# Will this change to a Trainium2 kernel pass its check?

The kernel runs 3 model parts in a row (gptneo, yuan, nllbd) on the 8 cores of one Trainium2 chip. It is written with Tile and Bass and kept as a source tree under src/, which a build step joins into one file. The check builds it, runs it in the instruction-level simulator with the race detector on, and compares the outputs with a reference. The source before the change passes.

## The change

~~~diff
--- a/src/nllbd/prepare.py
+++ b/src/nllbd/prepare.py
@@ -18,6 +18,7 @@
         pe.wait_ge(sem[RING_NAMES[load % RING]], 16 * (load // RING + 1))
     pe.wait_ge(sem["n_gb"], 6)
     pe.wait_ge(sem["y_mix"], 2)
+    pe.wait_ge(sem["n_meme"], 4)
     pe.wait_ge(sem["n_rowa"], i)
     pe.wait_ge(sem["n_rowv"], i)
     b = first(WIDTHS, BIAS[site])
--- a/src/nllbd/residual.py
+++ b/src/nllbd/residual.py
@@ -9,7 +9,7 @@
     pe, act, dve = nc.tensor, nc.scalar, nc.vector
     acc, load, at = mem["n_y"], (W_O, W_CO)[i], first(WIDTHS, ("nllbd_b_o", "nllbd_b_co")[i])
     pe.wait_ge(sem["n_xc"], 2 * i)
-    pe.wait_ge(sem["n_meme"], 5)
+    pe.wait_ge(sem["n_meme"], 4 + i)
     products.row(core, acc, mem["brow"][0:1, at : at + 128])
     pe.wait_ge(sem["n_x"], i)
     products.add(core, acc, [mem["y1_own"][:, 0:128]] if i == 0 else [mem["n_x_bf"], mem["n_x_lo"]])
--- a/src/nllbd/sources.py
+++ b/src/nllbd/sources.py
@@ -27,6 +27,7 @@
     pe, act, mem, sem = core.nc.tensor, core.nc.scalar, core.mem, core.sem
     pe.wait_ge(sem[RING_NAMES[W_CV % RING]], 16 * (W_CV // RING + 1))
     pe.wait_ge(sem["n_meme"], 4)
+    pe.wait_ge(sem["n_xc"], 2)
     at = first(WIDTHS, "nllbd_b_cv")
     for c in range(3):
         for r in range(8):
--- a/src/schedule.py
+++ b/src/schedule.py
@@ -42,15 +42,13 @@
     scores.new(core)
     rotary.expand(core, 1)
     softmax.run(core, 0)
-    scores.cached(core, 1, range(16))
+    scores.cached(core, 1, range(32))
     softmax.new_value(core, 0)
-    sources.flip(core)
-    scores.cached(core, 1, range(16, 32))
-    sources.keys(core)
-    sources.values(core)
     values.run(core, 0, range(2))
     softmax.run(core, 1)
     values.close(core, 0)
+    sources.flip(core)
+    sources.keys(core)
     softmax.new_value(core, 1)
     values.run(core, 1, range(4))
     values.close(core, 1)
@@ -75,7 +73,8 @@
     norms.send(core, 1, mem["n_x"], mem["n_x_bf"])
     residual.keep(core, 0)
     stream.issue(core, core.nc.scalar, nllbd.late(core, "c"), nllbd.W_CO)
-    warm.run(core, 8, "n_pt0", w)
+    sources.values(core)
+    warm.run(core, 2, "n_pt0", w)
     norms.project(core, 1)
     output.send(core)
     queries.run(core, 1)
~~~

## Review

The change moves sources.flip, sources.keys and sources.values in src/schedule.py and alters waits on n_meme and n_xc. What is the full order of calls in src/schedule.py around the moved lines?

~~~text
$ cat -n src/schedule.py | sed -n '1,80p'
1	from src.common import consts, exchange, stream, vectors, warm
2	from src.gptneo import down, norm, reduce, up
3	from src.gptneo import plan as gptneo
4	from src.nllbd import attend, ffn, prepare, queries, residual, sources
5	from src.nllbd import norm as norms
6	from src.nllbd import plan as nllbd
7	from src.nllbd import reduce as total
8	from src.yuan import keys, output, project, rotary, scores, softmax, values
9	from src.yuan import plan as yuan
10	SEMS = consts.NAMES + stream.RING_NAMES + vectors.NAMES + gptneo.SEMS + yuan.SEMS + nllbd.SEMS
11	REMOTE = nllbd.REMOTE
12	SLOTS = exchange.SLOTS + gptneo.SLOTS + yuan.SLOTS + nllbd.SLOTS
13	def run(core):
14	    gptneo.load_input(core)
15	    vectors.load(core)
16	    yuan.load_gain(core)
17	    mem, sync = core.mem, core.nc.sync
18	    stream.issue(core, sync, gptneo.stream(core), gptneo.UP)
19	    stream.issue(core, sync, yuan.stream(core, sync.partition_id(), nllbd.sources(core), nllbd.projections(core)), gptneo.END)
20	    consts.build(core)
21	    norm.run(core)
22	    pid = core.nc.gpsimd.partition_id()
23	    gptneo.own_input(core, pid)
24	    vectors.own_gains(core, pid)
25	    consts.build_late(core)
26	    up.run(core)
27	    vectors.spread_turns(core)
28	    down.run(core)
29	    reduce.send_parts(core)
30	    keys.transpose(core, range(0, 8))
31	    reduce.run(core)
32	    output.residual(core, pid)
33	    keys.transpose(core, range(8, 16))
34	    warm.run(core, 16, "y_sc0", mem["y_k0"][:, 0, :])
35	    project.run(core)
36	    rotary.turn(core)
37	    rotary.flip(core)
38	    prepare.columns(core)
39	    for n in range(16, 32):
40	        scores.cached(core, 0, [2 * n - 32, 2 * n - 31])
41	        keys.transpose(core, [n])
42	    scores.new(core)
43	    rotary.expand(core, 1)
44	    softmax.run(core, 0)
45	    scores.cached(core, 1, range(16))
46	    softmax.new_value(core, 0)
47	    sources.flip(core)
48	    scores.cached(core, 1, range(16, 32))
49	    sources.keys(core)
50	    sources.values(core)
51	    values.run(core, 0, range(2))
52	    softmax.run(core, 1)
53	    values.close(core, 0)
54	    softmax.new_value(core, 1)
55	    values.run(core, 1, range(4))
56	    values.close(core, 1)
57	    values.send(core)
58	    prepare.rows(core, 0)
59	    warm.run(core, 5, "warm", core.mem["y_v1"][:, 0, :])
60	    output.run(core, 0)
61	    norms.send(core, 0, core.mem["y1_own"][:, 0:128], core.mem["y1_own"][:, 0:128])
62	def decode(core):
63	    mem = core.mem
64	    w = mem["n_w_qkv"].rearrange("p r n -> p (r n)")[:, 0:512]
65	    stream.issue(core, core.nc.scalar, nllbd.late(core, "a"), nllbd.W_O)
66	    warm.run(core, 8, "n_rowp", w)
67	    norms.project(core, 0)
68	    total.clear(core)
69	    queries.run(core, 0)
70	    attend.run(core, 0)
71	    prepare.rows(core, 1)
72	    output.run(core, 1)
73	    warm.run(core, 2, "n_pt0", w)
74	    residual.add(core, 0)
75	    norms.send(core, 1, mem["n_x"], mem["n_x_bf"])
76	    residual.keep(core, 0)
77	    stream.issue(core, core.nc.scalar, nllbd.late(core, "c"), nllbd.W_CO)
78	    warm.run(core, 8, "n_pt0", w)
79	    norms.project(core, 1)
80	    output.send(core)
~~~

The three functions moved by the change live in src/nllbd/sources.py. Which engines, tiles and semaphores do flip, keys and values use there?

~~~text
$ cat -n src/nllbd/sources.py | sed -n '1,80p'
1	from src.common.stream import RING, RING_NAMES
2	from src.common.vectors import WIDTHS, first
3	from src.nllbd.plan import MEM, W_CK, W_CV
4	def flip(core):
5	    pe, act, mem, sem = core.nc.tensor, core.nc.scalar, core.mem, core.sem
6	    pe.wait_ge(sem[RING_NAMES[MEM % RING]], 16 * (MEM // RING + 1))
7	    pe.wait_ge(sem["y_kta"], 11)
8	    pe.wait_ge(sem["y_ktv"], 21)
9	    act.wait_ge(sem["y_sc"], 32)
10	    for c in range(3):
11	        for r in range(8):
12	            x = pe.transpose(mem[f"n_memp{c}"][:, r, :], mem["n_mem"][:, c, r::8], mem["ident"])
13	        x.then_inc(sem["n_mem"], 1)
14	        act.wait_ge(sem["n_mem"], c + 1)
15	        act.copy(mem["n_memT"][:, :, c, :], mem[f"n_memp{c}"]).then_inc(sem["n_meme"], 1)
16	def keys(core):
17	    pe, act, mem, sem = core.nc.tensor, core.nc.scalar, core.mem, core.sem
18	    pe.wait_ge(sem[RING_NAMES[W_CK % RING]], 16 * (W_CK // RING + 1))
19	    pe.wait_ge(sem["n_meme"], 3)
20	    for r in range(8):
21	        pe.matmul(mem["n_memk"], mem["n_w_ck"][:, r, :], mem["n_memT"][:, r].rearrange("p c t -> p (c t)"), start=r == 0, stop=False)
22	    at = first(WIDTHS, "nllbd_b_ck")
23	    pe.matmul(mem["n_memk"], mem["brow"][0:1, at : at + 128], mem["ones"][0:1, 0:1].to_broadcast([1, 384]), start=False, stop=True).then_inc(sem["n_mem"], 1)
24	    act.wait_ge(sem["n_mem"], 4)
25	    act.copy(mem["n_ckT"], mem["n_memk"]).then_inc(sem["n_meme"], 1)
26	def values(core):
27	    pe, act, mem, sem = core.nc.tensor, core.nc.scalar, core.mem, core.sem
28	    pe.wait_ge(sem[RING_NAMES[W_CV % RING]], 16 * (W_CV // RING + 1))
29	    pe.wait_ge(sem["n_meme"], 4)
30	    at = first(WIDTHS, "nllbd_b_cv")
31	    for c in range(3):
32	        for r in range(8):
33	            pe.matmul(mem["n_memv"][:, c, :], mem["n_memT"][:, r, c, :], mem["n_w_cv"][:, r, :], start=c == 0 and r == 0, stop=False, skip_group_check=True)
34	        x = pe.matmul(mem["n_memv"][:, c, :], mem["ones"][0:1, :], mem["brow"][0:1, at : at + 128], start=False, stop=True, skip_group_check=True)
35	    x.then_inc(sem["n_mem"], 1)
36	    act.wait_ge(sem["n_mem"], 5)
37	    act.copy(mem["n_cv"], mem["n_memv"]).then_inc(sem["n_meme"], 1)
~~~

src/schedule.py lines 47 to 50 run flip, keys and values inside the yuan phase; sources.py uses n_memp0 to n_memp2, n_memk, n_memv, n_memT, n_ckT, n_cv and counters n_mem and n_meme. Where are these tiles placed, and who else waits on them?

~~~text
$ grep -rnE 'n_mem|n_ckT|n_cv|n_w_cv|n_w_ck' src
src/nllbd/sources.py:12:            x = pe.transpose(mem[f"n_memp{c}"][:, r, :], mem["n_mem"][:, c, r::8], mem["ident"])
src/nllbd/sources.py:13:        x.then_inc(sem["n_mem"], 1)
src/nllbd/sources.py:14:        act.wait_ge(sem["n_mem"], c + 1)
src/nllbd/sources.py:15:        act.copy(mem["n_memT"][:, :, c, :], mem[f"n_memp{c}"]).then_inc(sem["n_meme"], 1)
src/nllbd/sources.py:19:    pe.wait_ge(sem["n_meme"], 3)
src/nllbd/sources.py:21:        pe.matmul(mem["n_memk"], mem["n_w_ck"][:, r, :], mem["n_memT"][:, r].rearrange("p c t -> p (c t)"), start=r == 0, stop=False)
src/nllbd/sources.py:23:    pe.matmul(mem["n_memk"], mem["brow"][0:1, at : at + 128], mem["ones"][0:1, 0:1].to_broadcast([1, 384]), start=False, stop=True).then_inc(sem["n_mem"], 1)
src/nllbd/sources.py:24:    act.wait_ge(sem["n_mem"], 4)
src/nllbd/sources.py:25:    act.copy(mem["n_ckT"], mem["n_memk"]).then_inc(sem["n_meme"], 1)
src/nllbd/sources.py:29:    pe.wait_ge(sem["n_meme"], 4)
src/nllbd/sources.py:33:            pe.matmul(mem["n_memv"][:, c, :], mem["n_memT"][:, r, c, :], mem["n_w_cv"][:, r, :], start=c == 0 and r == 0, stop=False, skip_group_check=True)
src/nllbd/sources.py:34:        x = pe.matmul(mem["n_memv"][:, c, :], mem["ones"][0:1, :], mem["brow"][0:1, at : at + 128], start=False, stop=True, skip_group_check=True)
src/nllbd/sources.py:35:    x.then_inc(sem["n_mem"], 1)
src/nllbd/sources.py:36:    act.wait_ge(sem["n_mem"], 5)
src/nllbd/sources.py:37:    act.copy(mem["n_cv"], mem["n_memv"]).then_inc(sem["n_meme"], 1)
src/nllbd/plan.py:4:SEMS = ["n_gb", "n_rows", "n_rowa", "n_rowv", "n_mem", "n_meme", "n_pay", "n_payt", "n_paye", "n_stat", "n_u", "n_post"]
src/nllbd/plan.py:16:    return [(core.mem["n_mem"], core.ins["nllbd_mem"][:, :].rearrange("(c p) d -> p c d", p=128), [("y_qkv", 2)]), *w]
src/nllbd/attend.py:8:    n, kT, small = 128 * BLOCKS[i], mem[("n_kT", "n_ckT")[i]], mem["small"]
src/nllbd/attend.py:9:    value = (lambda c: mem["n_out"][:, 256:384]) if i == 0 else (lambda c: mem["n_cv"][:, c, :])
src/nllbd/attend.py:12:        pe.wait_ge(sem["n_meme"], 5)
src/nllbd/residual.py:12:    pe.wait_ge(sem["n_meme"], 5)
src/common/arena.py:19:    "n_memT": (R4 + 22 * KB, (8, 3, 128), BF),
src/common/arena.py:49:    "n_mem": (R8, (3, 1024), BF),
src/common/arena.py:73:    "n_ckT": (R4 + 29 * KB, (384,), BF),
src/common/arena.py:74:    "n_cv": (R4 + 30 * KB, (3, 128), BF),
src/common/arena.py:126:    **{f"n_memp{c}": ((4, 5, 7)[c], (8, 128), BF) for c in range(3)},
src/common/arena.py:127:    "n_memk": (5, (384,), F32),
src/common/arena.py:128:    "n_memv": (7, (3, 128), F32),
~~~

The grep showed n_memp0 to n_memp2 in banks 4, 5, 7, n_memk in bank 5, n_memv in bank 7, n_memT at R4 + 22 KB and n_cv at R4 + 30 KB in src/common/arena.py. Which other tiles share those bytes?

~~~text
$ cat -n src/common/arena.py | sed -n '1,80p'
1	from src.common.types import BF, F32
2	KB = 1024
3	R1, R2, R3, R4, R5, R6, R7, R8 = (k * KB for k in (0, 32, 64, 88, 120, 152, 160, 162))
4	TOP = 206 * KB
5	REGIONS = {
6	    "g_w_up": (R1, (16, 1024), BF),
7	    "g_w_down": (R2, (8, 2048), BF),
8	    "y_k0": (R4, (32, 512), BF),
9	    "y_w_qkv": (R3, (3, 16, 256), BF),
10	    "y_k1": (R1, (32, 512), BF),
11	    "y_v0": (R2, (32, 512), BF),
12	    "y_v1": (R5, (32, 512), BF),
13	    "y_w_o0": (R8 + 26 * KB, (16, 128), BF),
14	    "y_w_o1": (R3, (16, 128), BF),
15	    "n_w_qkv": (R3 + 8 * KB, (8, 384), BF),
16	    **{f"n_w_{n}": (R3 + k * KB, (8, 128), BF) for n, k in (("o", 14), ("ck", 16), ("cv", 18), ("cq", 20), ("co", 22))},
17	    "n_w_up": (R4, (8, 512), BF),
18	    "n_w_down": (R4 + 8 * KB, (4, 1024), BF),
19	    "n_memT": (R4 + 22 * KB, (8, 3, 128), BF),
20	    "y_qx": (R6, (32, 128), BF),
21	    "y_px": (R7, (2, 32, 4, 4), BF),
22	}
23	GPTNEO = {
24	    "g_x": (R8, (2048,), BF),
25	    "g_xn": (R8 + 4 * KB, (2048,), BF),
26	    "g_hT": (R8 + 8 * KB, (16, 128), BF),
27	    "g_hidT": (R8 + 12 * KB, (8, 128), BF),
28	    "g_part": (R8 + 14 * KB, (8, 256), BF),
29	    "g_got": (R8 + 18 * KB, (8, 256), BF),
30	}
31	YUAN = {
32	    "y_y0T": (R8, (16, 128), BF),
33	    "y_t1": (R8 + 4 * KB, (4, 2, 64), F32),
34	    "y_t2": (R8 + 6 * KB, (4, 2, 64), F32),
35	    "y_qkv": (R8 + 8 * KB, (6, 128), BF),
36	    "y_qm": (R8 + 9 * KB + 512, (2, 128), BF),
37	    "y_km": (R8 + 10 * KB, (2, 128), BF),
38	    "y_vT": (R8 + 10 * KB + 512, (2, 128), BF),
39	    "y_diag": (R8 + 11 * KB, (128,), BF),
40	    "y_pv": (R8 + 14 * KB, (2, 128), F32),
41	    "y_s": (R8 + 12 * KB, (132,), F32),
42	    "y_p": (R8 + 12 * KB + 544, (132,), F32),
43	    "y_pb": (R8 + 13 * KB + 128, (128,), BF),
44	    "y_pt": (R8 + 13 * KB + 384, (4, 32), BF),
45	    "y_sq": (R8 + 14 * KB, (2048,), BF),
46	    "y_mix": (R8 + 18 * KB, (8, 2, 128), BF),
47	}
48	NLLBD = {
49	    "n_mem": (R8, (3, 1024), BF),
50	    "n_rows": (R1, (2, 1024), F32),
51	    "n_z": (R1 + 8 * KB, (512,), F32),
52	    "n_out": (R1 + 10 * KB, (512,), BF),
53	    "n_got": (R1 + 11 * KB, (8, 140), BF),
54	    "n_mixes": (R1 + 14 * KB, (8, 128), BF),
55	    "n_p": (R1 + 16 * KB, (2, 384), BF),
56	    "n_pb": (R1 + 19 * KB, (2, 384), BF),
57	    "n_pT": (R1 + 21 * KB, (2, 3, 128), BF),
58	    "n_part": (R1 + 23 * KB, (8, 128), BF),
59	    "n_parts": (R1 + 25 * KB, (8, 128), BF),
60	    "y2": (R1 + 27 * KB, (8, 128), BF),
61	    "n_hidT": (R1 + 29 * KB, (4, 128), BF),
62	    "n_x": (R1 + 30 * KB, (128,), F32),
63	    "n_x_bf": (R1 + 30 * KB + 512, (128,), BF),
64	    "n_x_lo": (R1 + 30 * KB + 768, (128,), BF),
65	    "n_y2_own": (R1 + 31 * KB, (128,), BF),
66	    "n_qT": (R1 + 31 * KB + 256, (128,), BF),
67	    "n_kT": (R1 + 31 * KB + 512, (128,), BF),
68	    "n_mix_own": (R1 + 31 * KB + 768, (128,), BF),
69	    "n_gb_a": (R8 + 6 * KB, (8, 2, 64), BF),
70	    "n_gb_c": (R8 + 15 * KB, (8, 2, 64), BF),
71	    "n_gb_m": (R8 + 42 * KB, (8, 2, 64), BF),
72	    "n_pay": (R4 + 28 * KB, (140,), BF),
73	    "n_ckT": (R4 + 29 * KB, (384,), BF),
74	    "n_cv": (R4 + 30 * KB, (3, 128), BF),
75	}
76	KEPT = {
77	    "y0": (R8 + 22 * KB, (8, 256), BF),
78	    "y1": (R8 + 26 * KB, (8, 256), BF),
79	    "brow": (R8 + 30 * KB, (3072,), BF),
80	    "y0_own": (R8 + 36 * KB, (256,), BF),
~~~

Bank numbers of the three transposed tiles and of n_memk and n_memv are at arena.py lines 126 to 128. Which other PSUM tiles are in banks 4, 5 and 7?

~~~text
$ cat -n src/common/arena.py | sed -n '81,131p'
81	    "y_mix_own": (R8 + 36 * KB + 512, (2, 128), BF),
82	    "y1_own": (R8 + 37 * KB, (256,), BF),
83	    "y0_res": (R8 + 37 * KB + 512, (2, 128), BF),
84	    "x_own": (R8 + 38 * KB, (256,), BF),
85	    "vrow": (R8 + 38 * KB + 512, (128,), BF),
86	    "mask": (R8 + 38 * KB + 768, (128,), BF),
87	    "ident": (R8 + 39 * KB, (128,), BF),
88	    "ones": (R8 + 39 * KB + 256, (128,), BF),
89	    "cs": (R8 + 39 * KB + 512, (2, 64), BF),
90	    "vec": (R8 + 40 * KB, (80,), F32),
91	    "vec_bf": (R8 + 40 * KB + 384, (80,), BF),
92	    "small": (R8 + 40 * KB + 576, (40,), F32),
93	    "y_gain": (R8 + 40 * KB + 832, (16,), F32),
94	    "y_gain_bf": (R8 + 40 * KB + 896, (16,), BF),
95	    "half": (R8 + 40 * KB + 736, (1,), F32),
96	    "gown": (R8 + 40 * KB + 768, (3,), F32),
97	}
98	SBUF = REGIONS | GPTNEO | YUAN | NLLBD | KEPT
99	PSUM = {
100	    "vec_p": (7, (80,), BF),
101	    "cs_p": (7, (128,), F32),
102	    **{f"t{i}": (i, (4, 128), BF) for i in range(4)},
103	    **{f"g_dn{i}": (i, (2, 256), F32) for i in range(4)},
104	    **{f"g_up{i}": (4 + i, (4, 128), F32) for i in range(2)},
105	    "g_y0": (6, (256,), F32),
106	    **{f"y_kt{i}": ((4, 5, 7)[i], (2, 512), BF) for i in range(3)},
107	    "y_qk": (6, (4, 2, 64), F32),
108	    "y_v": (0, (256,), F32),
109	    "y_tp": (1, (6, 128), BF),
110	    "y_sn": (1, (2, 128), F32),
111	    "y_pn": (1, (128,), F32),
112	    **{f"y_sc{i}": (2 + i, (128,), F32) for i in range(2)},
113	    **{f"y_mx{i}": ((0, 6)[i], (128,), F32) for i in range(2)},
114	    **{f"y_y1{c}": ((2, 5)[c], (128,), F32) for c in range(2)},
115	    "n_u0": (0, (256,), F32),
116	    "n_u1": (4, (256,), F32),
117	    "n_mx": (0, (128,), F32),
118	    "n_payp": (1, (128,), BF),
119	    "n_qp": (1, (128,), BF),
120	    "n_kp": (5, (128,), BF),
121	    **{f"n_htp{c}": ((1, 5)[c], (2, 128), BF) for c in range(2)},
122	    **{f"n_sc{h}": (2 + h, (384,), F32) for h in range(2)},
123	    **{f"n_dn{h}": (2 + h, (512,), F32) for h in range(2)},
124	    **{f"n_pt{h}": (4 + h, (3, 128), BF) for h in range(2)},
125	    "n_rowp": (6, (512,), F32),
126	    **{f"n_memp{c}": ((4, 5, 7)[c], (8, 128), BF) for c in range(3)},
127	    "n_memk": (5, (384,), F32),
128	    "n_memv": (7, (3, 128), F32),
129	    "n_y": (7, (128,), F32),
130	    "warm": (5, (512,), F32),
131	}
~~~

softmax.run(core, 1) now precedes sources.flip, while softmax.new_value(core, 1) still follows it. Which engines, waits and banks does src/yuan/softmax.py use?

~~~text
$ cat -n src/yuan/softmax.py | sed -n '1,39p'
1	from src.common.softmax import exponentials, shares
2	from src.common.types import ALU, FREE
3	from src.yuan.config import SCALE
4	def run(core, s):
5	    nc, mem, sem = core.nc, core.mem, core.sem
6	    act, dve = nc.scalar, nc.vector
7	    sc, row, p, pb, pt, small = (mem[n] for n in (f"y_sc{s}", "y_s", "y_p", "y_pb", "y_pt", "small"))
8	    at, soft = 8 * s, sem["y_soft"]
9	    dve.wait_ge(sem["y_sn"], 1)
10	    dve.scalar_tensor_tensor(p[:, 0:128], mem["y_sn"][:, s, :], 1.0, mem["ident"], ALU.mult, ALU.mult, accum_out=row[:, 128:129])
11	    dve.wait_ge(sem["y_sc"], 32 * s + 32)
12	    dve.tensor_copy(row[:, 0:128], sc).then_inc(soft, 1)
13	    dve.wait_ge(soft, at + 1)
14	    dve.reduce_max(small[:, 4:5], row[:, 0:129], FREE).then_inc(soft, 1)
15	    dve.wait_ge(soft, at + 2)
16	    dve.tensor_scalar(small[:, 5:6], small[:, 4:5], -SCALE, None, ALU.mult).then_inc(soft, 1)
17	    act.wait_ge(soft, at + 3)
18	    exponentials(core, p[:, 0:129], row[:, 0:129], small[:, 5:6], SCALE, small[:, 6:7]).then_inc(sem["y_exp"], 1)
19	    dve.wait_ge(sem["y_exp"], s + 1)
20	    shares(core, [(pb, p[:, 0:128]), (small[:, 8:9], p[:, 128:129])], small[:, 6:7], small[:, 7:8], "y_soft", at + 3)
21	    dve.wait_ge(soft, at + 5)
22	    dve.transpose(pt.rearrange("p j g -> p (j g)"), pb).then_inc(soft, 1)
23	    dve.wait_ge(soft, at + 7)
24	    dve.wait_ge(sem["zeros"], 1)
25	    for i in range(4):
26	        quad = slice(32 * i, 32 * i + 32)
27	        x = dve.tensor_copy(mem["y_px"][quad, s, :, :, i], pt[quad].rearrange("p j g -> p g j"))
28	    x.then_inc(soft, 1)
29	def new_value(core, s):
30	    pe, dve, mem, sem = core.nc.tensor, core.nc.vector, core.mem, core.sem
31	    dve.wait_ge(sem["y_soft"], 8 * s + 8)
32	    dve.wait_ge(sem["y_pn"], s)
33	    dve.tensor_scalar(mem["y_diag"], mem["ident"], mem["small"][:, 8:9], None, ALU.mult).then_inc(sem["y_dg"], 1)
34	    pe.wait_ge(sem["y_dg"], s + 1)
35	    pe.matmul(mem["y_pn"], mem["ones"], mem["y_diag"], start=True, stop=True).then_inc(sem["y_pn"], 1)
36	    dve.wait_ge(sem["y_pn"], s + 1)
37	    pn = mem["y_pn"].rearrange("p (l h g) -> p h g l", l=2, h=2)
38	    vT = mem["y_vT"].rearrange("p h (s g l) -> p s h g l", s=2, l=2)[:, s]
39	    dve.tensor_tensor(mem["y_pv"][:, s].rearrange("p (h g l) -> p h g l", h=2, l=2), pn, vT, ALU.mult).then_inc(sem["y_pv"], 1)
~~~

values.run(core, 0, range(2)) and values.close(core, 0) of src/yuan now stand ahead of sources.flip. Which banks, engines and counters do they use?

~~~text
$ cat -n src/yuan/values.py | sed -n '1,29p'
1	from src.common.exchange import gather
2	from src.common.stream import RING, RING_NAMES
3	from src.common.types import ALU
4	from src.yuan.plan import PARTS, V0, V1
5	def run(core, s, chunks):
6	    pe, mem, sem = core.nc.tensor, core.mem, core.sem
7	    acc, v, px = mem[f"y_mx{s}"], mem[f"y_v{s}"], mem["y_px"]
8	    if chunks[0] == 0:
9	        pe.wait_ge(sem["y_soft"], 8 * s + 8)
10	        pe.wait_ge(sem["y_qkv"], 2)
11	    for c in chunks:
12	        i = (V0, V1)[s] + c
13	        pe.wait_ge(sem[RING_NAMES[i % RING]], 16 * (i // RING + 1))
14	        for g in range(*PARTS[s][c]):
15	            for j in range(4):
16	                x = pe.matmul(acc[:, g::32], v[:, g, 128 * j : 128 * j + 128], px[:, s, g, j, :], start=g == j == 0, stop=j == 3, skip_group_check=True)
17	    if PARTS[s][chunks[-1]][1] == 32:
18	        x.then_inc(sem["y_mx"], 1)
19	def close(core, s):
20	    dve, mem, sem = core.nc.vector, core.mem, core.sem
21	    dve.wait_ge(sem["y_pv"], s + 1)
22	    dve.wait_ge(sem["y_mx"], s + 1)
23	    own = mem["y_mix_own"].rearrange("p h (s g l) -> p s h g l", s=2, l=2)[:, s]
24	    pv = mem["y_pv"][:, s].rearrange("p (h g l) -> p h g l", h=2, l=2)
25	    dve.tensor_tensor(own, mem[f"y_mx{s}"].rearrange("p (l h g) -> p h g l", l=2, h=2), pv, ALU.add).then_inc(sem["y_mix"], 1)
26	def send(core):
27	    core.nc.gpsimd.wait_ge(core.sem["y_mix"], 2)
28	    own = core.mem["y_mix_own"].rearrange("p h b -> p (h b)")
29	    gather(core, core.mem["y_mix"].rearrange("p r h b -> p r (h b)"), own, "y_mixes", "sent")
~~~

The change adds a wait for n_meme at 4 to src/nllbd/prepare.py. What does that function then read or write, and in which bank?

~~~text
$ cat -n src/nllbd/prepare.py | sed -n '1,35p'
1	from src.common.stream import RING, RING_NAMES
2	from src.common.vectors import ROWS, WIDTHS, first
3	from src.nllbd.config import BIAS, COL, SITES, WIDTH
4	from src.nllbd.plan import W_CQ, W_QKV, W_UP
5	def columns(core):
6	    pool, mem, sem = core.nc.gpsimd, core.mem, core.sem
7	    pool.wait_ge(sem["y_qkv"], 2)
8	    for s in SITES:
9	        for j, v in enumerate("gb"):
10	            at = first(ROWS, f"nllbd_{v}_{s}")
11	            vec = mem["vec_bf"][:, at : at + 8].unsqueeze(2).to_broadcast([128, 8, 64])
12	            pool.tensor_copy(mem[f"n_gb_{s}"][:, :, j, :], vec).then_inc(sem["n_gb"], 1)
13	def rows(core, i):
14	    pe, act, dve, mem, sem = core.nc.tensor, core.nc.scalar, core.nc.vector, core.mem, core.sem
15	    site = SITES[i]
16	    w, ps, cols = mem[("n_w_qkv", "n_w_cq", "n_w_up")[i]], mem["n_rowp"][:, : WIDTH[site]], slice(COL[site], COL[site] + WIDTH[site])
17	    for load in (range(W_QKV, W_QKV + 3), [W_CQ], [W_UP])[i]:
18	        pe.wait_ge(sem[RING_NAMES[load % RING]], 16 * (load // RING + 1))
19	    pe.wait_ge(sem["n_gb"], 6)
20	    pe.wait_ge(sem["y_mix"], 2)
21	    pe.wait_ge(sem["n_rowa"], i)
22	    pe.wait_ge(sem["n_rowv"], i)
23	    b = first(WIDTHS, BIAS[site])
24	    for r in range(8):
25	        if r == 7:
26	            pe.matmul(ps[64:128], mem["ones"][0:1, 0:64], mem["brow"][0:1, b : b + WIDTH[site]], start=False, stop=False)
27	        gb = mem[f"n_gb_{site}"][:, r].rearrange("p v c -> p (v c)")
28	        x = pe.matmul(ps, gb, w[:, r, :], start=r == 0, stop=r == 7)
29	    x.then_inc(sem["n_rows"], 1)
30	    for eng, half, j, done in ((act, ps[0:64], 0, "n_rowa"), (dve, ps[64:128], 1, "n_rowv")):
31	        eng.wait_ge(sem["n_rows"], i + 1)
32	        for to in (slice(0, 64), slice(64, 128)):
33	            out = mem["n_rows"][to, j, cols]
34	            x = act.copy(out, half) if eng is act else dve.tensor_copy(out, half)
35	        x.then_inc(sem[done], 1)
~~~

residual.add now waits for n_meme at 4 + i. Who raises n_xc, and which tiles does src/nllbd/residual.py use?

~~~text
$ cat -n src/nllbd/residual.py | sed -n '1,27p'
1	from src.common import products
2	from src.common.exchange import ARRIVED
3	from src.common.stream import RING, RING_NAMES
4	from src.common.types import ALU
5	from src.common.vectors import WIDTHS, first
6	from src.nllbd.plan import W_CO, W_O
7	def add(core, i):
8	    nc, mem, sem = core.nc, core.mem, core.sem
9	    pe, act, dve = nc.tensor, nc.scalar, nc.vector
10	    acc, load, at = mem["n_y"], (W_O, W_CO)[i], first(WIDTHS, ("nllbd_b_o", "nllbd_b_co")[i])
11	    pe.wait_ge(sem["n_xc"], 2 * i)
12	    pe.wait_ge(sem["n_meme"], 5)
13	    products.row(core, acc, mem["brow"][0:1, at : at + 128])
14	    pe.wait_ge(sem["n_x"], i)
15	    products.add(core, acc, [mem["y1_own"][:, 0:128]] if i == 0 else [mem["n_x_bf"], mem["n_x_lo"]])
16	    pe.wait_ge(sem[RING_NAMES[load % RING]], 16 * (load // RING + 1))
17	    pe.wait_ge(sem[("n_mix_a", "n_mix_c")[i]], ARRIVED)
18	    w = mem[("n_w_o", "n_w_co")[i]]
19	    products.chain(core, acc, [(mem["n_mixes"][:, r, :], w[:, r, :]) for r in range(8)], start=False).then_inc(sem["n_xs"], 1)
20	    act.wait_ge(sem["n_xs"], i + 1)
21	    act.copy(mem["n_x_bf"], acc).then_inc(sem["n_xc"], 1)
22	    dve.wait_ge(sem["n_xc"], 2 * i + 1)
23	    dve.tensor_copy(mem["n_x"], acc).then_inc(sem["n_xc"], 1)
24	def keep(core, i):
25	    dve, mem, sem = core.nc.vector, core.mem, core.sem
26	    dve.wait_ge(sem["n_xc"], 2 * i + 2)
27	    dve.tensor_tensor(mem["n_x_lo"], mem["n_x"], mem["n_x_bf"], ALU.subtract).then_inc(sem["n_x"], 1)
~~~

attend.run waits for n_meme at 5 at line 12. Under which site does it wait, and what do its other waits and tiles show?

~~~text
$ cat -n src/nllbd/attend.py | sed -n '1,46p'
1	from src.common.exchange import gather
2	from src.common.softmax import exponentials, shares
3	from src.common.types import FREE
4	from src.nllbd.config import BLOCKS
5	def run(core, i):
6	    nc, mem, sem = core.nc, core.mem, core.sem
7	    pe, act, dve, pool = nc.tensor, nc.scalar, nc.vector, nc.gpsimd
8	    n, kT, small = 128 * BLOCKS[i], mem[("n_kT", "n_ckT")[i]], mem["small"]
9	    value = (lambda c: mem["n_out"][:, 256:384]) if i == 0 else (lambda c: mem["n_cv"][:, c, :])
10	    pe.wait_ge(sem["n_flipe"], (2, 3)[i])
11	    if i == 1:
12	        pe.wait_ge(sem["n_meme"], 5)
13	    for h in range(2):
14	        hs = slice(64 * h, 64 * h + 64)
15	        pe.matmul(mem[f"n_sc{h}"][:, :n], mem["n_qT"][hs, :], kT[hs, :], start=i == 1, stop=True).then_inc(sem["n_sc"], 1)
16	    for h in range(2):
17	        dve.wait_ge(sem["n_sc"], 2 * i + h + 1)
18	        dve.reduce_max(small[:, 32 + h : 33 + h], mem[f"n_sc{h}"][:, :n], FREE, negate=True).then_inc(sem["n_max"], 1)
19	    for h in range(2):
20	        act.wait_ge(sem["n_max"], 2 * i + h + 1)
21	        exponentials(core, mem["n_p"][:, h, :n], mem[f"n_sc{h}"][:, :n], small[:, 32 + h : 33 + h], 1.0, small[:, 34 + h : 35 + h]).then_inc(sem["n_exp"], 1)
22	    for h in range(2):
23	        dve.wait_ge(sem["n_exp"], 2 * i + h + 1)
24	        part = (mem["n_pb"][:, h, :n], mem["n_p"][:, h, :n])
25	        shares(core, [part], small[:, 34 + h : 35 + h], small[:, 36 + h : 37 + h], "n_prob", 4 * i + 2 * h)
26	        pe.wait_ge(sem["n_prob"], 4 * i + 2 * h + 2)
27	        for c in range(BLOCKS[i]):
28	            x = pe.transpose(mem[f"n_pt{h}"][:, c, :], mem["n_pb"][:, h, 128 * c : 128 * c + 128], mem["ident"])
29	        x.then_inc(sem["n_pt"], 1)
30	    act.wait_ge(sem["n_pt"], 2 * i + 1)
31	    act.copy(mem["n_pT"][:, 0, : BLOCKS[i], :], mem["n_pt0"][:, : BLOCKS[i], :]).then_inc(sem["n_pte"], 1)
32	    dve.wait_ge(sem["n_pt"], 2 * i + 2)
33	    dve.tensor_copy(mem["n_pT"][:, 1, : BLOCKS[i], :], mem["n_pt1"][:, : BLOCKS[i], :]).then_inc(sem["n_ptv"], 1)
34	    pe.wait_ge(sem["n_post"], (4, 6)[i])
35	    for h in range(2):
36	        hs = slice(64 * h, 64 * h + 64)
37	        pe.wait_ge(sem[("n_pte", "n_ptv")[h]], i + 1)
38	        for c in range(BLOCKS[i]):
39	            x = pe.matmul(mem["n_mx"][hs, :], value(c)[:, hs], mem["n_pT"][:, h, c, :], start=c == 0, stop=c == BLOCKS[i] - 1)
40	    x.then_inc(sem["n_mix"], 1)
41	    act.wait_ge(sem["n_mix"], i + 1)
42	    if i == 1:
43	        act.wait_ge(sem["sent"], 96)
44	    act.copy(mem["n_mix_own"], mem["n_mx"]).then_inc(sem["n_mixe"], 1)
45	    pool.wait_ge(sem["n_mixe"], i + 1)
46	    gather(core, mem["n_mixes"], mem["n_mix_own"], ("n_mix_a", "n_mix_c")[i], "sent")
~~~

residual.py line 23 raises n_xc to 2 after the last read of n_y, and n_w_cv at R3 + 18 KB shares its bytes with y_w_qkv, which takes 24 KB from R3. The users of banks 4, 5 and 7 are the open hazard; arena.py places y_y11 in bank 5 together with n_memk. Which waits does the PE pass in src/yuan/output.py before it writes there, and who reads it?

~~~text
$ cat -n src/yuan/output.py | sed -n '1,28p'
1	import concourse.bass as bass
2	from src.common import products
3	from src.common.exchange import ARRIVED, to_first
4	from src.common.stream import RING, RING_NAMES
5	from src.yuan.plan import W_O
6	def residual(core, pid):
7	    pool, mem, sem = core.nc.gpsimd, core.mem, core.sem
8	    pool.wait_ge(sem["g_y0_all"], ARRIVED)
9	    y0 = mem["y0"].rearrange("p r f -> p (r f)")
10	    for c in range(2):
11	        i = pool.tensor_copy(mem["y0_res"][:, c, :], y0[:, bass.ds(pid * 128 + 1024 * c, 128)])
12	    i.then_inc(sem["y_res"], 1)
13	def run(core, c):
14	    pe, dve, mem, sem = core.nc.tensor, core.nc.vector, core.mem, core.sem
15	    acc, mix, w = mem[f"y_y1{c}"], mem["y_mix"], mem[f"y_w_o{c}"]
16	    i = W_O[c]
17	    pe.wait_ge(sem[RING_NAMES[i % RING]], 16 * (i // RING + 1))
18	    pe.wait_ge(sem["y_soft"], 16)
19	    pe.wait_ge(sem["n_ptv"], c)
20	    pe.wait_ge(sem["y_res"], 1)
21	    products.add(core, acc, [mem["y0_res"][:, c, :]], start=True)
22	    pe.wait_ge(sem["y_mixes"], ARRIVED)
23	    products.chain(core, acc, [(mix[:, k // 2, k % 2, :], w[:, k, :]) for k in range(16)], start=False).then_inc(sem["y_out"], 1)
24	    dve.wait_ge(sem["y_out"], c + 1)
25	    dve.tensor_copy(mem["y1_own"][:, 128 * c : 128 * c + 128], acc).then_inc(sem["y_y1"], 1)
26	def send(core):
27	    core.nc.gpsimd.wait_ge(core.sem["y_y1"], 2)
28	    to_first(core, core.mem["y1"], core.mem["y1_own"], "n_y1")
~~~

sources.py line 33 writes n_memv blocks 1 and 2 with start False over a bank that n_y used last, so the zeroing rule of start decides wrong values. What do the docs say on start and the zero region?

~~~text
$ grep -rnE 'zero.?region|pending.?zero|2 ?KB.*(zero|start)|start=True' docs
(library or docs, not printed)
~~~

docs 02-psum.md: a matmul with start True clears the written marks of the whole 2 KB bank in the 32-partition quadrants that it writes, here all four, so n_memv blocks 1 and 2 overwrite what n_memp2 left. Does the check on the changed kernel confirm that it passes?

## Verdict

1. The change moves flip and keys behind values.close(core, 0), and sources.values into decode behind residual.add(core, 0).
2. Bank 5: n_memk shares it with warm and y_y11. PE formerly passed n_meme 4 in sources.values; now prepare.rows waits for 4 before both. In between PE uses banks 1 and 6. Bank 4 (n_u1, n_pt0) comes later still.
3. Bank 7, the weightiest risk: n_memp2, then n_y, then n_memv, then n_y. n_meme 4 follows the ACT copy of n_memp2. n_xc 2 follows the ACT and DVE reads of n_y (residual.py 21 to 23) before n_memv is written. residual.add(core, 1) waits for 5, raised after n_memv is read. The start at c == 0 clears the marks of the whole bank.
4. SBUF: n_memT ends at R4 + 28 KB; n_w_up ends at R4 + 8 KB and n_w_down at R4 + 16 KB, n_pay starts at R4 + 28 KB. n_w_cv at R3 + 18 KB and n_mem at R8 have no later writer in the arena. ACT still waits for y_sc 32.
5. Cycles: exp of softmax 1 needs y_sc 64, which PE issues before flip. In decode attend waits for n_meme 5 after sources.values.
6. Nothing fires.

Forecast: passes.

## The check

~~~text
tile_stack_gptneo_yuan_nllbd.py: 40 modules, 1188 lines
Relative error of output 0 in the simulator: 2.730e-03
Relative error of output 1 in the simulator: 3.998e-03
Relative error of output 2 in the simulator: 6.322e-03
1 passed
~~~

## What the pass rests on

The check confirmed the forecast that the kernel passes, with three outputs compared. The wait for n_xc at 2 in src/nllbd/sources.py is the new order between the last read of n_y and the first write of n_memv, both in bank 7. Without it, does the run fail, and by which message?

The wait for n_xc at 2 in sources.values makes PE hold its first n_memv product in bank 7 until the DVE copy of n_y (residual.py line 23) is finished. Without it, PE has only passed n_xc at 1 in norms.send(core, 1), which covers the ACT copy of n_y. The DVE copy starts at that same count, so nothing orders it with the n_memv products, which overwrite the same 128 columns.

~~~diff
--- a/src/nllbd/sources.py
+++ b/src/nllbd/sources.py
@@ -27,7 +27,6 @@
     pe, act, mem, sem = core.nc.tensor, core.nc.scalar, core.mem, core.sem
     pe.wait_ge(sem[RING_NAMES[W_CV % RING]], 16 * (W_CV // RING + 1))
     pe.wait_ge(sem["n_meme"], 4)
-    pe.wait_ge(sem["n_xc"], 2)
     at = first(WIDTHS, "nllbd_b_cv")
     for c in range(3):
         for r in range(8):
~~~

The race detector should report a data race, RaceCondition on bank 7 between the DVE tensor_copy at src/nllbd/residual.py line 23 and a PE matmul of sources.values into n_memv; the build itself should succeed.

~~~text
tile_stack_gptneo_yuan_nllbd.py: 40 modules, 1187 lines
E   concourse.bass_interp.WorkerRaceCondition: Worker process crashed during simulation: 2 (exit code 1), 3 (exit code 1), 5 (exit code 1), 6 (exit code 1), 7 (exit code 1), 8 (exit code 1)
E   Worker 2 raised bass_rust.PsumBankConflict: PSUM bank conflict (core 1): DVE READ(bank7) and the earlier PE WRITE(bank7) both use PSUM bank 7, partitions 0-31, and nothing orders them: the earlier instruction is PE instruction #1177 and engine DVE is only synchronized with PE instructions through #1175. Two engines may not access one 2048-byte PSUM bank within the same 32-partition quadrant at the same time, reads included and whether or not their bytes overlap (here partitions 0-127 on PE and 0-127 on DVE): the bank is one single-ported RAM per partition and the hardware does not arbitrate. On trn2 the NEFF runs to completion and NRT reports TRAINIUM_NC_ERROR_TYPE_PSUM_COLLISION (NRT_EXEC_COMPLETED_WITH_ERR, code 1004), a colliding read can return corrupted data and a colliding Activation or DVE write is mostly dropped; measured for every pairing of a PE write, an Activation read or write and a DVE read or write in one block, clean across quadrants and across banks. Order the two with a semaphore wait, or put them on different banks. (neuron-cc's scheduler fences such pairs, in 
E   Prior Instruction I-2010 :  PE Matmult wait:S[n_meme]>=4 out=[dt.float32@bank7_set:[[512, 128], [1, 128]]] in=[dt.bfloat16@timed_kernel/n_w_cv_148_set:[[1024, 128], [1, 128]], dt.bfloat16@timed_kernel/n_memT_1554_set:[[3072, 128], [1, 128]]] start_tensor_calc=True stop_tensor_calc=False tile_size=(128, 128) tile_position=(0, 0)  layer=timed_kernel
E   Current Instruction I-1983 : DVE TensorCopy wait:S[n_xc]>=1 out=[dt.float32@timed_kernel/n_x_1982_set:[[128, 128], [1, 128]]] in=[dt.float32@bank7_set:[[512, 128], [1, 128]]]  update:S[n_xc]++1 layer=timed_kernel
E   Prior WRITE AP: PhysicalAccessPattern(ap=[[512, 128], [1, 128]], offset=0, dtype=dt.float32, dynamic_ap_info=None, memref='bank7', memsetref='bank7_set', shape_register=None, bass_ap=None)
E   Current READ AP: PhysicalAccessPattern(ap=[[512, 128], [1, 128]], offset=0, dtype=dt.float32, dynamic_ap_info=None, memref='bank7', memsetref='bank7_set', shape_register=None, bass_ap=None)
E   Prior Instruction Traceback:
E     File "test_sim_stack_gptneo_yuan_nllbd.py", line 1161, in test_tile_stack_gptneo_yuan_nllbd
E       _rtest()
E     File "test_sim_stack_gptneo_yuan_nllbd.py", line 867, in test_tile_stack_gptneo_yuan_nllbd
E       _ret = tile_stack_gptneo_yuan_nllbd_kernel(tc, ins, outs)
E     File "src/main.py:24, in tile_stack_gptneo_yuan_nllbd_kernel
E       schedule__decode(core)
E     File "src/schedule.py:76, in schedule__decode
E       nllbd_sources__values(core)
E     File "src/nllbd/sources.py:33, in nllbd_sources__values
E       pe.matmul(mem["n_memv"][:, c, :], mem["n_memT"][:, r, c, :], mem["n_w_cv"][:, r, :], start=c == 0 and r == 0, stop=False, skip_group_check=True)
E   Current Instruction Traceback:
E     File "test_sim_stack_gptneo_yuan_nllbd.py", line 1161, in test_tile_stack_gptneo_yuan_nllbd
E       _rtest()
E     File "test_sim_stack_gptneo_yuan_nllbd.py", line 867, in test_tile_stack_gptneo_yuan_nllbd
E       _ret = tile_stack_gptneo_yuan_nllbd_kernel(tc, ins, outs)
E     File "src/main.py:24, in tile_stack_gptneo_yuan_nllbd_kernel
E       schedule__decode(core)
E     File "src/schedule.py:72, in schedule__decode
E       nllbd_residual__add(core, 0)
E     File "src/nllbd/residual.py:23, in nllbd_residual__add
E       dve.tensor_copy(mem["n_x"], acc).then_inc(sem["n_xc"], 1)
E   (The other workers' errors are in this exception's `raised`, and on stderr.)
1 failed
~~~

## Why

In the changed kernel, sources.values writes n_memv into PSUM bank 7 after residual.add(core, 0) has used that bank for n_y. The added PE wait for n_xc at 2 in src/nllbd/sources.py holds that write until the DVE copy at src/nllbd/residual.py line 23 has read n_y. With that wait removed, worker 2 raised PsumBankConflict: nothing ordered this DVE read and the PE matmul of sources.py line 33. The runs do not isolate the new n_meme waits in prepare.py and residual.py.

In both passing versions, the writes of PE to bank 7 in sources.values and residual.add came behind counts raised once the bank's previous tile had been read; with the n_xc wait of sources.values gone, the run failed.

Read before the verdict: src/schedule.py:1-80, src/nllbd/sources.py:1-80, src/common/arena.py:1-80, src/common/arena.py:81-131, src/yuan/softmax.py:1-39, src/yuan/values.py:1-29, src/nllbd/prepare.py:1-35, src/nllbd/residual.py:1-27, src/nllbd/attend.py:1-46, src/yuan/output.py:1-28.
